# Will this change to a Trainium2 kernel pass its check?

The kernel runs 3 model parts in a row (llama1b, internvit, internlm) on the 8 cores of one Trainium2 chip. It is written with Tile and Bass and kept as a source tree under src/, which a build step joins into one file. The check builds it, runs it in the instruction-level simulator with the race detector on, and compares the outputs with a reference. The source before the change passes.

## The change

~~~diff
--- a/src/common/banks.py
+++ b/src/common/banks.py
@@ -8,7 +8,9 @@
         self.ring, self.n = [Bank(self.tensor[:, i, :]) for i in range(8)], 0
     def next(self, lane):
         b = self.ring[self.n % 8]
+        assert b.free != "held", f"bank {self.n % 8} is taken again before its reader is known"
         self.n += 1
         lane.wait(b.free)
+        b.free = "held"
         return b
 
--- a/src/common/sections.py
+++ b/src/common/sections.py
@@ -13,7 +13,7 @@
         wide = [*placed, e.banks.tensor[:], *(e.stream.tensors[s][:] for s in sorted(e.stream.touched))]
         for lane in e.lanes:
             if lane.count > before[lane.name]:
-                end = Gate(e.tc, f"{name}_{lane.name}", placed if lane is e.pool else wide)
+                end = Gate(e.tc, f"{name}_{lane.name}", [] if lane is e.pool else wide)
                 lane.wait((lane.sem, lane.count))
                 lane.eng.sem_inc(end.sem, 1)
                 done[end.raise_by(1)] = end.tensors
--- a/src/internvit/attention.py
+++ b/src/internvit/attention.py
@@ -1,15 +1,20 @@
 from src.common.names import AF, AXIS, OP
 def scores(e, u):
-    nc, a, pe, dve = e.nc, e.arena, e.pe, e.dve
+    nc, a, pe = e.nc, e.arena, e.pe
     here = slice(128 * u, 128 * u + 128)
-    top = a.small2[:, 16 + 4 * (u % 2) : 20 + 4 * (u % 2)]
+    e.at["scores2", u] = []
     pe.wait(*(e.at["qkv2", i, u0] for i in (0, 1) for u0 in (0, 2)))
-    dve.wait(e.at.get(("maxT2", u - 2)), e.at.get(("max2", u - 2)))
     for hs, lo, hi in (([0], 0, 512), ([1], 0, 512), ([0, 1], 512, 640)):
         b, w = e.banks.next(pe), hi - lo
         for i, h in enumerate(hs):
             ins = nc.tensor.matmul(out=b.f[:, i * w : (i + 1) * w], lhsT=a.q2T[:, h, here], rhs=a.k2T[:, h, lo:hi], start=True, stop=True)
-        dve.wait(pe.mark(ins))
+        e.at["scores2", u].append((b, pe.mark(ins), hs, lo, w))
+def maxima(e, u):
+    nc, a, dve = e.nc, e.arena, e.dve
+    top = a.small2[:, 16 + 4 * (u % 2) : 20 + 4 * (u % 2)]
+    dve.wait(e.at.get(("maxT2", u - 2)), e.at.get(("max2", u - 2)))
+    for b, m, hs, lo, w in e.at["scores2", u]:
+        dve.wait(m)
         at = (2 if lo else 0) + hs[0]
         b.free = dve.mark(nc.vector.tensor_reduce(out=top[:, at : at + len(hs)], in_=b.f[:, 0 : len(hs) * w].rearrange("p (h n) -> p h n", n=w), axis=AXIS.X, op=OP.max, negate=True))
     dve.wait(b.free, e.at["maxT", 5])
@@ -63,7 +68,7 @@
     for q in range(2):
         b = e.banks.next(pe)
         m = e.at["part2", u, "pe"] = pe.mark(nc.tensor.matmul(out=b.f[:], lhsT=a.mix2T[:, u % 2], rhs=wo[:, 512 * q : 512 * q + 512], start=True, stop=True))
-        lane, copy = e.act, nc.scalar.copy
+        lane, copy = ((e.act, nc.scalar.copy), (e.dve, nc.vector.tensor_copy))[q]
         lane.wait(m)
         b.free = e.at["part2", u, q] = lane.mark(copy(out=a.part2[:, u, 512 * q : 512 * q + 512], in_=b.f[:]))
 def send(e, lo, hi):
--- a/src/internvit/mlp.py
+++ b/src/internvit/mlp.py
@@ -28,7 +28,7 @@
     w = view(e.stream.tensor("w2_down"), [4, 1024])
     pe.wait(e.at["fold", 1], e.at["gelu", min(u, 1), 3])
     part = a.partM[:, (4, 0, 1, 2, 3)[u], :]
-    free = [e.at["r4", "sent"], e.at["r5", "sent"], e.at["values2", 4]]
+    free = [e.at["values2", 4]] if u == 0 else [e.at["r5", "sent"], e.at["r6", "sent"]]
     for q in range(2):
         b = e.banks.next(pe)
         for j in range(4):
--- a/src/llama/attention.py
+++ b/src/llama/attention.py
@@ -1,9 +1,7 @@
 from src.common.names import AF, AXIS, OP
 def scores(e, t):
-    nc, a, pe, dve = e.nc, e.arena, e.pe, e.dve
+    nc, a, pe = e.nc, e.arena, e.pe
     here, n = slice(128 * t, 128 * t + 128), 128 * (t + 1)
-    z = a.z[:, t % 2, :, 64]
-    top = a.small[:, 24 + 8 * (t % 2) : 32 + 8 * (t % 2)]
     pe.wait(e.at["heads", t], e.at["mask"])
     main = min(n, 512)
     per = 512 // main
@@ -11,7 +9,7 @@
     if n > 512:
         tail = n - 512
         groups += [(list(range(h, h + 512 // tail)), 512, n) for h in range(0, 4, 512 // tail)]
-    dve.wait(e.at.get(("maxT", t - 2)))
+    e.at["scores", t] = []
     for hs, lo, hi in groups:
         b, w = e.banks.next(pe), hi - lo
         for i, h in enumerate(hs):
@@ -20,10 +18,18 @@
             ins = nc.tensor.matmul(out=o, lhsT=a.qT[:, h, here], rhs=a.kT[:, lo:hi], start=True, stop=not last)
             if last:
                 ins = nc.tensor.matmul(out=o[:, w - 128 : w], lhsT=a.ident[:], rhs=a.mask[:], start=False, stop=True)
-        dve.wait(pe.mark(ins))
-        dst = z[:, hs[0] : hs[-1] + 1] if n <= 512 else top[:, (4 if lo else 0) + hs[0] : (4 if lo else 0) + hs[-1] + 1]
+        e.at["scores", t].append((b, pe.mark(ins), hs, lo, w))
+def maxima(e, t):
+    nc, a, dve = e.nc, e.arena, e.dve
+    z, top = a.z[:, t % 2, :, 64], a.small[:, 24 + 8 * (t % 2) : 32 + 8 * (t % 2)]
+    wide = t > 3
+    dve.wait(e.at.get(("maxT", t - 2)))
+    for b, m, hs, lo, w in e.at["scores", t]:
+        dve.wait(m)
+        at = (4 if lo else 0) + hs[0]
+        dst = top[:, at : at + len(hs)] if wide else z[:, hs[0] : hs[-1] + 1]
         b.free = dve.mark(nc.vector.tensor_reduce(out=dst, in_=b.f[:, 0 : len(hs) * w].rearrange("p (h n) -> p h n", n=w), axis=AXIS.X, op=OP.max, negate=True))
-    if n > 512:
+    if wide:
         dve.wait(b.free)
         dve.mark(nc.vector.tensor_tensor(out=z, in0=top[:, 0:4], in1=top[:, 4:8], op=OP.min))
     e.at["max", t] = (dve.sem, dve.count)
--- a/src/llama/tail.py
+++ b/src/llama/tail.py
@@ -37,7 +37,7 @@
 def sum_right(e, q):
     nc, a, dve = e.nc, e.arena, e.dve
     cols = slice(512 * (q % 2), 512 * (q % 2) + 512)
-    got = lambda i: e.at[{0: "r0", 1: "r0", 2: "r2", 3: "r2", 4: "r4", 5: "r5", 6: "r5"}[i], "got"]
+    got = lambda i: e.at[{0: "r0", 1: "r0", 2: "r2", 3: "r2", 4: "r4", 5: "r5", 6: "r6"}[i], "got"]
     b = e.banks.next(e.pe)
     pieces = [(0, a.recvR[:, 0, cols], got(0))] if q < 2 else [(t, a.recvR[:, t + 1, cols], got(t + 1)) for t in range(6)]
     dve.wait(rows.gather(e, b, pieces))
--- a/src/schedule.py
+++ b/src/schedule.py
@@ -13,13 +13,13 @@
 from src.internvit import plan as iv_plan
 from src.internvit import tail as iv_tail
 from src.llama import attention, front, middle, mlp, plan, tail
-STEPS = {"F": front.turn, "Q": front.project, "R": front.rotary, "H": front.heads, "S": attention.scores, "M": attention.max_rows,
+STEPS = {"F": front.turn, "Q": front.project, "R": front.rotary, "H": front.heads, "S": attention.scores, "D": attention.maxima, "M": attention.max_rows,
          "T": attention.weights, "V": attention.values, "X": attention.mix_columns, "W": attention.output}
-FIRST = "F0 F1 Q0 R0 F2 Q1 R1 H0 Q2 R2 H1 S0 M0 S1 H2 T0 M1 S2 V0 T1 X0 M2 V1 W0 T2 X1 W1 V2 X2 W2"
-SECOND = "F3 F4 Q3 R3 F5 Q4 R4 H3 Q5 R5 H4 S3 H5 M3 S4 T3 M4 V3 T4 X3 A0 S5 W3 V4 M5 X4 B0 T5 W4 V5 X5 W5"
-IV = {"S": iv_attention.scores, "M": iv_attention.max_rows, "T": iv_attention.weights, "V": iv_attention.values, "X": iv_attention.mix_columns, "W": iv_attention.output,
+FIRST = "F0 Q0 R0 F1 Q1 R1 F2 H0 S0 D0 Q2 R2 H1 M0 S1 D1 T0 H2 S2 V0 X0 D2 M1 T1 W0 V1 X1 M2 T2 W1 V2 X2 F3 W2"
+SECOND = "F4 Q3 R3 F5 Q4 R4 A0 H3 Q5 R5 S3 D3 B0 H4 M3 T3 H5 S4 V3 X3 D4 W3 M4 T4 S5 V4 X4 D5 W4 M5 T5 V5 X5 W5"
+IV = {"S": iv_attention.scores, "D": iv_attention.maxima, "M": iv_attention.max_rows, "T": iv_attention.weights, "V": iv_attention.values, "X": iv_attention.mix_columns, "W": iv_attention.output,
       "R": tail.right, "N": iv_middle.norm, "P": iv_middle.spread}
-ATTEND = "S0 S1 M0 R4 T0 M1 V0 T1 X0 S2 W0 V1 M2 X1 T2 W1 S3 V2 X2 M3 W2 T3 N0 S4 V3 X3 M4 W3 T4 P0 V4 X4 W4 R5"
+ATTEND = "S0 D0 S1 D1 M0 R4 T0 M1 S2 V0 X0 D2 T1 W0 S3 M2 V1 X1 D3 T2 W1 S4 M3 V2 X2 D4 T3 W2 N0 M4 V3 X3 T4 W3 P0 V4 X4 W4 R5 R6"
 def run(tc, ins, outs):
     e = Env(tc, ins, outs)
     nc, a = tc.nc, e.arena
@@ -39,18 +39,19 @@
             if u % 2 == 0:
                 iv_mlp.send(e, u - 1, u + 1)
     store(e, pid, 0, y0)
-    with section(e, "internlm"):
+    with section(e, "internlm_up"):
         lm_mlp.up(e, 0)
         iv_tail.run(e, 1)
         iv_tail.run(e, 2)
         e.exchange.to_rank0("y1", y1, a.y1[0:112, :], [y1, a.y1], [e.at["y1", i] for i in range(3)])
+    store(e, pid, 1, y1)
+    with section(e, "internlm_down"):
         lm_mlp.up(e, 1)
         lm_mlp.down(e, 0)
         lm_mlp.down(e, 1)
         lm_mlp.rows_out(e, 0)
         lm_mlp.rows_out(e, 1)
         e.exchange.to_rank0("y2", y2, a.y2[16:32, :], [y2, a.y2], [e.at["y2", side, q] for side in range(2) for q in range(2)])
-    store(e, pid, 1, y1)
     nc.sync.dma_start(out=outs[2][:, :].rearrange("(c i) n -> c i n", i=16), in_=y2[0:6], cond=pid < 1)
 def llama_attention(e, pid):
     e.stream.want(*plan.loads(e.ins), *iv_plan.loads(e.ins), *lm_plan.loads(e.ins))
@@ -111,8 +112,8 @@
     tail.sum_left(e, 1)
     iv_front.norm(e, 1)
     tail.right(e, 1)
+    iv_front.spread(e, 1)
     tail.send_right(e, 0, 2)
-    iv_front.spread(e, 1)
     tail.right(e, 2)
     tail.right(e, 3)
     tail.send_right(e, 2, 4)
@@ -122,27 +123,23 @@
     iv_front.value_rows(e)
     for step in ATTEND.split():
         IV[step[0]](e, int(step[1]))
-        if step == "R4":
-            tail.send_right(e, 4, 5)
-        if step == "W0":
-            iv_attention.send(e, 0, 1)
-        if step == "W2":
-            iv_attention.send(e, 1, 3)
-        if step == "W4":
-            e.stream.release("w2_qkvo", e.at["part2", 4, "pe"], e.at["qkv2", 1])
-            iv_attention.send(e, 3, 5)
-            e.exchange.credit("part2 free", [a.h3Tb[:]], [e.at[o, "sent"] for o in ("o20", "o21", "o23")])
+        if step in ("R4", "R5", "R6"):
+            i = int(step[1])
+            tail.send_right(e, i, i + 1)
+        if step in ("W0", "W2", "W4"):
+            u = int(step[1])
+            iv_attention.send(e, max(u - 1, 0), u + 1)
+    e.stream.release("w2_qkvo", e.at["part2", 4, "pe"], e.at["qkv2", 1])
+    e.exchange.credit("part2 free", [a.h3Tb[:]], [e.at[o, "sent"] for o in ("o20", "o21", "o23")])
+    e.exchange.credit("hid free", [a.h4T[:], a.recv4[:]], [e.at["down"]])
 def internvit_middle(e, y0):
     a = e.arena
     iv_middle.norm(e, 1)
     iv_mlp.up(e, 0)
     e.nc.scalar.preload_act_table_set("natural_log_exp_and_others")
-    tail.right(e, 6)
+    iv_middle.spread(e, 1)
     for j in range(0, 8, 2):
-        e.stream.release(("w_down", j), e.at["down"])
-    tail.send_right(e, 5, 7)
-    e.exchange.credit("hid free", [a.h4T[:], a.recv4[:]], [e.at["down"]])
-    iv_middle.spread(e, 1)
+        e.stream.release(("w_down", j), e.at["down"], e.at["h31", "got"])
     iv_mlp.down(e, 0)
     iv_mlp.send(e, 0, 1)
     for q in (2, 3, 0, 1):
~~~

## Review

The change alters bank handout, section gates, the step order of both attentions, exchange sends and the partM guard. This read is to show how src/schedule.py orders the sections and steps before the change.

~~~text
$ cat -n src/schedule.py | sed -n '1,80p'
1	from src.common import consts
2	from src.common.env import Env
3	from src.common.names import BF
4	from src.common.sections import section
5	from src.common.rows import first_row
6	from src.internlm import front as lm_front
7	from src.internlm import mlp as lm_mlp
8	from src.internlm import plan as lm_plan
9	from src.internvit import attention as iv_attention
10	from src.internvit import front as iv_front
11	from src.internvit import middle as iv_middle
12	from src.internvit import mlp as iv_mlp
13	from src.internvit import plan as iv_plan
14	from src.internvit import tail as iv_tail
15	from src.llama import attention, front, middle, mlp, plan, tail
16	STEPS = {"F": front.turn, "Q": front.project, "R": front.rotary, "H": front.heads, "S": attention.scores, "M": attention.max_rows,
17	         "T": attention.weights, "V": attention.values, "X": attention.mix_columns, "W": attention.output}
18	FIRST = "F0 F1 Q0 R0 F2 Q1 R1 H0 Q2 R2 H1 S0 M0 S1 H2 T0 M1 S2 V0 T1 X0 M2 V1 W0 T2 X1 W1 V2 X2 W2"
19	SECOND = "F3 F4 Q3 R3 F5 Q4 R4 H3 Q5 R5 H4 S3 H5 M3 S4 T3 M4 V3 T4 X3 A0 S5 W3 V4 M5 X4 B0 T5 W4 V5 X5 W5"
20	IV = {"S": iv_attention.scores, "M": iv_attention.max_rows, "T": iv_attention.weights, "V": iv_attention.values, "X": iv_attention.mix_columns, "W": iv_attention.output,
21	      "R": tail.right, "N": iv_middle.norm, "P": iv_middle.spread}
22	ATTEND = "S0 S1 M0 R4 T0 M1 V0 T1 X0 S2 W0 V1 M2 X1 T2 W1 S3 V2 X2 M3 W2 T3 N0 S4 V3 X3 M4 W3 T4 P0 V4 X4 W4 R5"
23	def run(tc, ins, outs):
24	    e = Env(tc, ins, outs)
25	    nc, a = tc.nc, e.arena
26	    pid = nc.sync.partition_id()
27	    y0, y1, y2 = (nc.dram_tensor(n, s, BF) for n, s in (("y0_all", [8, 112, 2048]), ("y1_all", [8, 112, 1024]), ("y2_all", [8, 16, 2048])))
28	    with section(e, "llama"):
29	        llama_attention(e, pid)
30	        llama_mlp(e)
31	    with section(e, "internvit"):
32	        internvit_attention(e)
33	        internvit_middle(e, y0)
34	    with section(e, "internvit_mlp"):
35	        iv_mlp.up(e, 1)
36	        e.nc.scalar.preload_act_table_set("silu_and_others")
37	        for u in range(1, 5):
38	            iv_mlp.down(e, u)
39	            if u % 2 == 0:
40	                iv_mlp.send(e, u - 1, u + 1)
41	    store(e, pid, 0, y0)
42	    with section(e, "internlm"):
43	        lm_mlp.up(e, 0)
44	        iv_tail.run(e, 1)
45	        iv_tail.run(e, 2)
46	        e.exchange.to_rank0("y1", y1, a.y1[0:112, :], [y1, a.y1], [e.at["y1", i] for i in range(3)])
47	        lm_mlp.up(e, 1)
48	        lm_mlp.down(e, 0)
49	        lm_mlp.down(e, 1)
50	        lm_mlp.rows_out(e, 0)
51	        lm_mlp.rows_out(e, 1)
52	        e.exchange.to_rank0("y2", y2, a.y2[16:32, :], [y2, a.y2], [e.at["y2", side, q] for side in range(2) for q in range(2)])
53	    store(e, pid, 1, y1)
54	    nc.sync.dma_start(out=outs[2][:, :].rearrange("(c i) n -> c i n", i=16), in_=y2[0:6], cond=pid < 1)
55	def llama_attention(e, pid):
56	    e.stream.want(*plan.loads(e.ins), *iv_plan.loads(e.ins), *lm_plan.loads(e.ins))
57	    consts.load_gains(e, ["llama1b_g_a"], e.nc.scalar)
58	    front.trig(e, 0)
59	    e.nc.scalar.preload_act_table_set("natural_log_exp_and_others")
60	    front.trig(e, 1)
61	    consts.fill(e)
62	    front.trig(e, 2)
63	    for step in FIRST.split():
64	        STEPS[step[0]](e, int(step[1]))
65	        if step == "F1":
66	            consts.load_biases(e)
67	            consts.load_gains(e, [n for n in consts.GAINS if n != "llama1b_g_a"], e.nc.sync)
68	        if step in ("F0", "F1", "F2"):
69	            front.trig(e, 3 + int(step[1]))
70	    middle.own(e, pid)
71	    consts.turn_biases(e)
72	    for step in SECOND.split():
73	        if step == "A0":
74	            middle.residual(e, 0)
75	        elif step == "B0":
76	            middle.spread(e, 0)
77	        else:
78	            STEPS[step[0]](e, int(step[1]))
79	    through = [(lane.sem, lane.count) for lane in (e.pe, e.act, e.dve, e.pool)]
80	    e.stream.join(12, *through)
~~~

The first part of src/schedule.py gave the old section order. This read is to show which gates, tensors and waits src/common/sections.py sets at a section's end.

~~~text
$ cat -n src/common/sections.py | sed -n '1,60p'
1	from contextlib import contextmanager
2	from src.common.lanes import Gate
3	@contextmanager
4	def section(e, name):
5	    before = {lane.name: lane.count for lane in e.lanes}
6	    e.gates.clear()
7	    e.stream.touched.clear()
8	    e.arena.touched.clear()
9	    done = {}
10	    with e.tc.tile_critical(name=name, done=done):
11	        yield
12	        placed = [t[:] for t in e.arena.touched.values()]
13	        wide = [*placed, e.banks.tensor[:], *(e.stream.tensors[s][:] for s in sorted(e.stream.touched))]
14	        for lane in e.lanes:
15	            if lane.count > before[lane.name]:
16	                end = Gate(e.tc, f"{name}_{lane.name}", placed if lane is e.pool else wide)
17	                lane.wait((lane.sem, lane.count))
18	                lane.eng.sem_inc(end.sem, 1)
19	                done[end.raise_by(1)] = end.tensors
20	        for g in e.gates:
21	            if all(lane.seen.get(g.sem.num, 0) < g.count for lane in e.lanes):
22	                done[g.sem, g.count] = [t[:] for t in g.tensors]
~~~

Which files make up src and which lie there for placement, exchange and lanes?

~~~text
$ wc -l src/*
    1 src/NAME
  206 src/build.py
   88 src/common/arena.py
   13 src/common/banks.py
   61 src/common/consts.py
   21 src/common/env.py
   44 src/common/exchange.py
   18 src/common/lanes.py
    8 src/common/names.py
    7 src/common/norm.py
   24 src/common/rows.py
   22 src/common/sections.py
   11 src/common/shards.py
   30 src/common/stream.py
   30 src/internlm/front.py
   57 src/internlm/mlp.py
   11 src/internlm/plan.py
   72 src/internvit/attention.py
   70 src/internvit/front.py
   27 src/internvit/middle.py
   47 src/internvit/mlp.py
   35 src/internvit/norms.py
   25 src/internvit/plan.py
   14 src/internvit/tail.py
   90 src/llama/attention.py
   74 src/llama/front.py
   59 src/llama/middle.py
   41 src/llama/mlp.py
   24 src/llama/plan.py
   47 src/llama/tail.py
    6 src/main.py
  160 src/schedule.py
 1443 total
~~~

sections.py lines 14 to 19 build one Gate per lane that moved, and the change leaves the pool's Gate without tensors. Where does arena.py place each tile?

~~~text
$ cat -n src/common/arena.py | sed -n '1,80p'
1	from math import prod
2	from src.common.names import BF, F32
3	SLOT, SLOTS = 8192, 12
4	TOP = SLOT * SLOTS
5	PLAN = {
6	    "ident": (TOP, [128, 128], BF),
7	    "mask": (TOP + 256, [128, 128], BF),
8	    "pick": (TOP + 512, [128, 208], BF),
9	    "cols": (TOP + 928, [128, 8], F32),
10	    "gains": (TOP + 960, [128, 80], BF),
11	    "z": (TOP + 1312, [128, 2, 4, 65], BF),
12	    "small": (TOP + 2368, [128, 48], F32),
13	    "eps": (TOP + 2560, [128, 1], F32),
14	    "small2": (TOP + 112832, [128, 64], F32),
15	    "ones": (TOP + 113088, [128, 112], BF),
16	    "x1": (TOP + 2592, [128, 2048], F32),
17	    "own": (TOP + 10784, [128, 2048], BF),
18	    "y0": (TOP + 10784, [128, 2048], BF),
19	    "xn": (TOP + 14880, [128, 2048], BF),
20	    "junk": (TOP + 14880, [128, 2048], BF),
21	    "xn2": (TOP + 14880, [128, 1024], BF),
22	    "brow": (TOP + 16928, [33, 1024], BF),
23	    "hs": (TOP + 18976, [128, 2, 16, 48], BF),
24	    "vecrows": (TOP + 18976, [128, 128], BF),
25	    "hs2a": (TOP + 18976, [128, 8, 32], BF),
26	    "hs2b": (TOP + 19488, [128, 8, 48], BF),
27	    "hs3a": (TOP + 20256, [128, 8, 16], BF),
28	    "hs3b": (TOP + 20512, [128, 8, 64], BF),
29	    "hs4": (TOP + 21536, [128, 16, 16], BF),
30	    "hTA": (TOP + 22048, [128, 8, 768], BF),
31	    "silu": (TOP + 34336, [128, 2, 384], F32),
32	    "pT": (TOP + 37408, [128, 2, 6, 4, 128], BF),
33	    "part": (TOP + 49696, [128, 3, 2048], BF),
34	    "recvA": (TOP + 61984, [128, 3, 2048], BF),
35	    "recvB": (TOP + 74272, [128, 3, 2048], BF),
36	    "xT": (TOP + 86560, [128, 2, 16, 128], BF),
37	    "qT": (TOP + 94752, [128, 4, 768], BF),
38	    "kT": (TOP + 100896, [128, 768], BF),
39	    "v": (TOP + 102432, [128, 6, 65], BF),
40	    "qk": (TOP + 103232, [128, 2, 5, 64], F32),
41	    "rot_a": (TOP + 105792, [128, 5, 64], F32),
42	    "rot_b": (TOP + 107072, [128, 5, 64], F32),
43	    "turned": (TOP + 108352, [128, 2, 5, 64], BF),
44	    "trig": (TOP + 109632, [128, 3, 6, 32], BF),
45	    "mix": (TOP + 110784, [128, 2, 4, 64], BF),
46	    "mixT": (TOP + 111808, [128, 2, 2, 128], BF),
47	    "hTB": (TOP + 37408, [128, 8, 768], BF),
48	    "hid": (TOP + 49696, [128, 8, 768], BF),
49	    "partL": (TOP + 61984, [128, 5, 1024], BF),
50	    "recvL": (TOP + 72224, [128, 5, 1024], BF),
51	    "recvR": (TOP + 22048, [128, 7, 1024], BF),
52	    "flat": (TOP + 91680, [128, 1024], BF),
53	    "h2Ta": (TOP + 36384, [128, 8, 256], BF),
54	    "h2Tb": (TOP + 40480, [128, 8, 384], BF),
55	    "v2": (TOP + 46624, [128, 5, 2, 65], BF),
56	    "v2T": (TOP + 47936, [128, 640], BF),
57	    "mix2": (TOP + 47936, [128, 2, 128], BF),
58	    "mix2T": (TOP + 48448, [128, 2, 128], BF),
59	    "q2T": (TOP + 82464, [128, 2, 640], BF),
60	    "k2T": (TOP + 85024, [128, 2, 640], BF),
61	    "p2T": (TOP + 66080, [128, 2, 10, 128], BF),
62	    "part2": (TOP + 36384, [128, 5, 1024], BF),
63	    "recv2": (TOP + 72224, [128, 5, 1024], BF),
64	    "x1b": (TOP + 87584, [128, 1024], F32),
65	    "h3Ta": (TOP + 93728, [128, 8, 128], BF),
66	    "h3Tb": (TOP + 36384, [128, 8, 512], BF),
67	    "hid2": (TOP + 82464, [128, 4, 640], BF),
68	    "recvM": (TOP + 46624, [128, 1, 1024], BF),
69	    "partM": (TOP + 61984, [128, 5, 1024], BF),
70	    "y1": (TOP + 91680, [128, 1024], BF),
71	    "h4T": (TOP + 49696, [128, 8, 256], BF),
72	    "recv4": (TOP + 53792, [128, 2, 1024], BF),
73	    "part4": (TOP + 57888, [128, 2048], BF),
74	    "hid3T": (TOP + 22048, [128, 8, 96], BF),
75	    "silu3": (TOP + 23584, [128, 2, 384], F32),
76	    "y2": (TOP + 2592, [128, 2048], BF),
77	}
78	LATE = (TOP + 96448, TOP + 104640)
79	END = max(at + (4 if dt is F32 else 2) * prod(shape[1:]) for at, shape, dt in PLAN.values())
80	class Arena:
~~~

The file list shows src/common/exchange.py with 44 lines. Which semaphores do the sends and credits use?

~~~text
$ cat -n src/common/exchange.py | sed -n '1,44p'
1	from concourse.replica_groups import get_cc_xor_peer_info
2	from src.common.names import ALL
3	ARRIVALS = 3 * 16 + 4 * 8
4	class Exchange:
5	    def __init__(self, e):
6	        self.e, self.first = e, True
7	    def send(self, name, out, src, tensors, after, repeat=None, rearrange=None, **sizes):
8	        e = self.e
9	        got, sent = e.gate("got_" + name, tensors[:1]), e.gate("sent_" + name, tensors[1:])
10	        e.pool.wait(*after)
11	        extra = dict(bir_kernel_barrier=ALL) if self.first else {}
12	        self.first = False
13	        kind = dict(repeat=repeat) if repeat else dict(rearrange=rearrange)
14	        e.nc.gpsimd.remote_dma_broadcast_einops(out, src, remote_sem=got.sem, local_sem=sent.sem, sizes=sizes or None, **kind, **extra)
15	        e.at[name, "got"] = got.raise_by(16)
16	        e.at[name, "sent"] = sent.raise_by(e.nc.gpsimd.remote_dma_broadcast_local_sem_inc)
17	    def credit(self, name, buffers, after):
18	        e = self.e
19	        gate, sent = e.gate("credit_" + name, []), e.gate("said_" + name, [])
20	        e.pool.wait(*after)
21	        word = e.nc.gpsimd.remote_sem_update_broadcast(gate.sem, sent.sem, replica_group_size=8, release=buffers)
22	        e.at[name] = gate.raise_by(word.ins.remote_sem_inc())
23	        e.at[name, "sent"] = sent.raise_by(word.ins.local_sem_inc())
24	    def to_rank0(self, name, out, src, tensors, after):
25	        e, g = self.e, self.e.nc.gpsimd
26	        got, sent = e.gate("got_" + name, tensors[:1]), e.gate("sent_" + name, tensors[1:])
27	        e.pool.wait(*after)
28	        for arm in g.switch_core_id(n=512):
29	            rank = arm.logical % 8
30	            if rank:
31	                to = get_cc_xor_peer_info(arm.logical, rank, node_id_4=arm.node_id_4)
32	                engines = bin(to.peer_dma_mask).count("1")
33	                assert engines == (16 if rank < 4 else 8)
34	                g.remote_dma(out[rank], src, got.sem, sent.sem, pid=to.peer_pid, routing_id=to.peer_routing_id, dma_engine_mask=to.peer_dma_mask)
35	                g.sem_inc(got.sem, ARRIVALS)
36	                if engines < 16:
37	                    g.sem_inc(sent.sem, 16 - engines)
38	            else:
39	                g.sem_inc(sent.sem, 16)
40	        e.at[name, "got"], e.at[name, "sent"] = got.raise_by(ARRIVALS), sent.raise_by(16)
41	        own = e.gate("own_" + name, tensors)
42	        e.act.wait(*after)
43	        e.nc.scalar.dma_start(out=out[0], in_=src).then_inc(own.sem, 16)
44	        e.at[name, "own"] = own.raise_by(16)
~~~

The file list shows src/llama/tail.py with 47 lines. Which names r0 to r6 are sent by send_right and read by sum_right?

~~~text
$ cat -n src/llama/tail.py | sed -n '1,47p'
1	from src.common import rows
2	from src.common.names import OP
3	from src.llama import mlp
4	PIECE_SLOT = (0, 1, 2, 3, 0, 0, 1)
5	def left(e, t):
6	    a = e.arena
7	    for q in range(2):
8	        e.at["left", t, q] = mlp.down(e, t, q, a.partL[:, t - 1, 512 * q : 512 * q + 512])
9	def send_left(e, half):
10	    a = e.arena
11	    lo, hi = ((0, 2), (2, 5))[half]
12	    e.exchange.send(f"l{half}", a.recvL[:, lo:hi, :], a.partL[:, lo:hi, :], [a.recvL, a.partL], [e.at["left", hi, q] for q in range(2)], rearrange="R (S i) t n -> S (R i) t n", i=16)
13	def clear(e):
14	    e.pool.wait(e.at["columns", 1])
15	    e.at["y0 clear"] = e.pool.mark(e.nc.gpsimd.memset(e.arena.y0[32:64, 0:1024], 0.0))
16	    e.pool.wait(e.at["y0 clear"])
17	def sum_left(e, half):
18	    nc, a, dve = e.nc, e.arena, e.dve
19	    dve.wait(e.at["y0 clear"])
20	    rw = slice(64 * half, 64 * half + 48)
21	    for q in range(2):
22	        cols = slice(512 * q, 512 * q + 512)
23	        b = e.banks.next(e.pe)
24	        dve.wait(rows.gather(e, b, [(t, a.recvL[:, t - 1, cols], e.at[f"l{half}", "got"]) for t in ((1, 2), (3, 4, 5))[half]]))
25	        b.free = e.at["y0", half, q] = dve.mark(nc.vector.tensor_tensor(out=a.y0[rw, cols], in0=b.f[rw, :], in1=a.x1[rw, cols], op=OP.add))
26	def right(e, i):
27	    a = e.arena
28	    t, side, slot = max(i - 1, 0), min(i, 1), PIECE_SLOT[i]
29	    sent = {0: "l0", 1: "l0", 2: "l1", 3: "l1", 4: "r0", 5: "r4", 6: "r0"}[i]
30	    for q in range(2):
31	        e.at["right", i, q] = mlp.down(e, t, 2 * side + q, a.partL[:, slot, 512 * q : 512 * q + 512], [e.at[sent, "sent"]])
32	def send_right(e, lo, hi):
33	    a = e.arena
34	    s = PIECE_SLOT[lo]
35	    after = [e.at["right", hi - 1, q] for q in range(2)] + [e.at["l1", "got"]]
36	    e.exchange.send(f"r{lo}", a.recvR[:, lo:hi, :], a.partL[:, s : s + hi - lo, :], [a.recvR, a.partL], after, rearrange="R (S i) t n -> S (R i) t n", i=16)
37	def sum_right(e, q):
38	    nc, a, dve = e.nc, e.arena, e.dve
39	    cols = slice(512 * (q % 2), 512 * (q % 2) + 512)
40	    got = lambda i: e.at[{0: "r0", 1: "r0", 2: "r2", 3: "r2", 4: "r4", 5: "r5", 6: "r5"}[i], "got"]
41	    b = e.banks.next(e.pe)
42	    pieces = [(0, a.recvR[:, 0, cols], got(0))] if q < 2 else [(t, a.recvR[:, t + 1, cols], got(t + 1)) for t in range(6)]
43	    dve.wait(rows.gather(e, b, pieces))
44	    n = 16 if q < 2 else 112
45	    out = slice(512 * q, 512 * q + 512)
46	    dve.wait(e.at["normed2", 0], e.at["normed2", 1])
47	    b.free = e.at["y0_all"] = dve.mark(nc.vector.tensor_tensor(out=a.y0[0:n, out], in0=b.f[0:n, :], in1=a.x1[0:n, out], op=OP.add))
~~~

The file list shows src/internvit/attention.py with 72 lines. Which tiles are shared by pairs of steps, and which waits guard them?

~~~text
$ cat -n src/internvit/attention.py | sed -n '1,72p'
1	from src.common.names import AF, AXIS, OP
2	def scores(e, u):
3	    nc, a, pe, dve = e.nc, e.arena, e.pe, e.dve
4	    here = slice(128 * u, 128 * u + 128)
5	    top = a.small2[:, 16 + 4 * (u % 2) : 20 + 4 * (u % 2)]
6	    pe.wait(*(e.at["qkv2", i, u0] for i in (0, 1) for u0 in (0, 2)))
7	    dve.wait(e.at.get(("maxT2", u - 2)), e.at.get(("max2", u - 2)))
8	    for hs, lo, hi in (([0], 0, 512), ([1], 0, 512), ([0, 1], 512, 640)):
9	        b, w = e.banks.next(pe), hi - lo
10	        for i, h in enumerate(hs):
11	            ins = nc.tensor.matmul(out=b.f[:, i * w : (i + 1) * w], lhsT=a.q2T[:, h, here], rhs=a.k2T[:, h, lo:hi], start=True, stop=True)
12	        dve.wait(pe.mark(ins))
13	        at = (2 if lo else 0) + hs[0]
14	        b.free = dve.mark(nc.vector.tensor_reduce(out=top[:, at : at + len(hs)], in_=b.f[:, 0 : len(hs) * w].rearrange("p (h n) -> p h n", n=w), axis=AXIS.X, op=OP.max, negate=True))
15	    dve.wait(b.free, e.at["maxT", 5])
16	    e.at["max2", u] = dve.mark(nc.vector.tensor_tensor(out=a.z[:, u % 2, 0:2, 64], in0=top[:, 0:2], in1=top[:, 2:4], op=OP.min))
17	def max_rows(e, u):
18	    nc, a, pe, act = e.nc, e.arena, e.pe, e.act
19	    b = e.banks.next(pe)
20	    pe.wait(e.at["max2", u])
21	    for h in range(2):
22	        ins = nc.tensor.transpose(out=b.b[0:65, 128 * h : 128 * h + 128], in_=a.z[:, u % 2, h, :], identity=a.ident[:])
23	    e.at["maxT2", u] = pe.mark(ins)
24	    act.wait(e.at["maxT2", u])
25	    b.free = e.at["row2", u] = act.mark(nc.scalar.copy(out=a.q2T[64:65, :, 128 * u : 128 * u + 128], in_=b.b[64:65, 0:256].rearrange("p (h n) -> p h n", h=2)))
26	def weights(e, u):
27	    nc, a, pe, act = e.nc, e.arena, e.pe, e.act
28	    here = slice(128 * u, 128 * u + 128)
29	    pe.wait(e.at["row2", u])
30	    act.wait(e.at.get(("values2", u - 2)), e.at["r2", "sent"])
31	    for b0 in range(0, 10, 4):
32	        b, n = e.banks.next(pe), min(4, 10 - b0)
33	        for i in range(n):
34	            h, r = divmod(b0 + i, 5)
35	            ins = nc.tensor.matmul(out=b.f[:, 128 * i : 128 * i + 128], lhsT=a.k2T[:, h, 128 * r : 128 * r + 128], rhs=a.q2T[:, h, here], start=True, stop=True)
36	        e.at["weights2", u] = pe.mark(ins)
37	        act.wait(e.at["weights2", u])
38	        b.free = e.at["exp2", u] = act.mark(nc.scalar.activation(out=a.p2T[:, u % 2, b0 : b0 + n], in_=b.f[:, 0 : 128 * n].rearrange("p (b n) -> p b n", n=128), func=AF.Exp, scale=0.125))
39	def values(e, u):
40	    nc, a, pe, dve = e.nc, e.arena, e.pe, e.dve
41	    b = e.banks.next(pe)
42	    pe.wait(e.at["exp2", u], e.at["v2"])
43	    for h in range(2):
44	        for r in range(5):
45	            ins = nc.tensor.matmul(out=b.f[:, 65 * h : 65 * h + 65], lhsT=a.p2T[:, u % 2, 5 * h + r, :], rhs=a.v2[:, r, h, :], start=r == 0, stop=r == 4)
46	    e.at["values2", u] = pe.mark(ins)
47	    o = b.f[:, 0:130].rearrange("p (h n) -> p h n", h=2)
48	    inv = a.small2[:, 24 + 2 * (u % 2) : 26 + 2 * (u % 2)].unsqueeze(2)
49	    dve.wait(e.at["values2", u], e.at.get(("mix2", u - 2)))
50	    dve.wait(dve.mark(nc.vector.reciprocal(out=inv, in_=o[:, :, 64:65])), e.at.get(("mixT2", u - 2)), e.at["v2T"])
51	    b.free = e.at["mix2", u] = dve.mark(nc.vector.tensor_tensor(out=a.mix2[:, u % 2].rearrange("p (h n) -> p h n", h=2), in0=o[:, :, 0:64], in1=inv.broadcast_to([128, 2, 64]), op=OP.mult))
52	def mix_columns(e, u):
53	    nc, a, pe, dve = e.nc, e.arena, e.pe, e.dve
54	    b = e.banks.next(pe)
55	    pe.wait(e.at["mix2", u])
56	    e.at["mixT2", u] = pe.mark(nc.tensor.transpose(out=b.b[:, 0:128], in_=a.mix2[:, u % 2], identity=a.ident[:]))
57	    dve.wait(e.at["mixT2", u], e.at.get(("part2", u - 2, "pe")))
58	    b.free = e.at["mixed2", u] = dve.mark(nc.vector.tensor_copy(out=a.mix2T[:, u % 2], in_=b.b[:, 0:128]))
59	def output(e, u):
60	    nc, a, pe = e.nc, e.arena, e.pe
61	    wo = e.stream.tensor("w2_qkvo")[:, 3072:4096]
62	    pe.wait(e.at["mixed2", u], e.at["fold", 0])
63	    for q in range(2):
64	        b = e.banks.next(pe)
65	        m = e.at["part2", u, "pe"] = pe.mark(nc.tensor.matmul(out=b.f[:], lhsT=a.mix2T[:, u % 2], rhs=wo[:, 512 * q : 512 * q + 512], start=True, stop=True))
66	        lane, copy = e.act, nc.scalar.copy
67	        lane.wait(m)
68	        b.free = e.at["part2", u, q] = lane.mark(copy(out=a.part2[:, u, 512 * q : 512 * q + 512], in_=b.f[:]))
69	def send(e, lo, hi):
70	    a = e.arena
71	    after = [e.at["part2", hi - 1, q] for q in range(2)] + [e.at["h21", "got"]]
72	    e.exchange.send(f"o2{lo}", a.recv2[:, lo:hi, :], a.part2[:, lo:hi, :], [a.recv2, a.part2], after, rearrange="R (S i) t n -> S (R i) t n", i=16)
~~~

The file list shows src/llama/attention.py with 90 lines. Which tiles are shared by pairs of steps there, and which waits guard them?

~~~text
$ cat -n src/llama/attention.py | sed -n '1,80p'
1	from src.common.names import AF, AXIS, OP
2	def scores(e, t):
3	    nc, a, pe, dve = e.nc, e.arena, e.pe, e.dve
4	    here, n = slice(128 * t, 128 * t + 128), 128 * (t + 1)
5	    z = a.z[:, t % 2, :, 64]
6	    top = a.small[:, 24 + 8 * (t % 2) : 32 + 8 * (t % 2)]
7	    pe.wait(e.at["heads", t], e.at["mask"])
8	    main = min(n, 512)
9	    per = 512 // main
10	    groups = [(list(range(h, h + per)), 0, main) for h in range(0, 4, per)]
11	    if n > 512:
12	        tail = n - 512
13	        groups += [(list(range(h, h + 512 // tail)), 512, n) for h in range(0, 4, 512 // tail)]
14	    dve.wait(e.at.get(("maxT", t - 2)))
15	    for hs, lo, hi in groups:
16	        b, w = e.banks.next(pe), hi - lo
17	        for i, h in enumerate(hs):
18	            o = b.f[:, i * w : (i + 1) * w]
19	            last = hi == n
20	            ins = nc.tensor.matmul(out=o, lhsT=a.qT[:, h, here], rhs=a.kT[:, lo:hi], start=True, stop=not last)
21	            if last:
22	                ins = nc.tensor.matmul(out=o[:, w - 128 : w], lhsT=a.ident[:], rhs=a.mask[:], start=False, stop=True)
23	        dve.wait(pe.mark(ins))
24	        dst = z[:, hs[0] : hs[-1] + 1] if n <= 512 else top[:, (4 if lo else 0) + hs[0] : (4 if lo else 0) + hs[-1] + 1]
25	        b.free = dve.mark(nc.vector.tensor_reduce(out=dst, in_=b.f[:, 0 : len(hs) * w].rearrange("p (h n) -> p h n", n=w), axis=AXIS.X, op=OP.max, negate=True))
26	    if n > 512:
27	        dve.wait(b.free)
28	        dve.mark(nc.vector.tensor_tensor(out=z, in0=top[:, 0:4], in1=top[:, 4:8], op=OP.min))
29	    e.at["max", t] = (dve.sem, dve.count)
30	def max_rows(e, t):
31	    nc, a, pe, act = e.nc, e.arena, e.pe, e.act
32	    b = e.banks.next(pe)
33	    pe.wait(e.at["max", t])
34	    for h in range(4):
35	        ins = nc.tensor.transpose(out=b.b[0:65, 128 * h : 128 * h + 128], in_=a.z[:, t % 2, h, :], identity=a.ident[:])
36	    e.at["maxT", t] = pe.mark(ins)
37	    act.wait(e.at["maxT", t], e.at["max", t])
38	    b.free = e.at["row", t] = act.mark(nc.scalar.copy(out=a.qT[64:65, :, 128 * t : 128 * t + 128], in_=b.b[64:65, 0:512].rearrange("p (h n) -> p h n", h=4)))
39	def weights(e, t):
40	    nc, a, pe, act = e.nc, e.arena, e.pe, e.act
41	    here = slice(128 * t, 128 * t + 128)
42	    pe.wait(e.at["row", t])
43	    act.wait(e.at.get(("values", t - 2)))
44	    for r in range(t + 1):
45	        b = e.banks.next(pe)
46	        ins = nc.tensor.matmul(out=b.f[:], lhsT=a.kT[:, 128 * r : 128 * r + 128], rhs=a.qT[:, :, here], start=True, stop=r < t)
47	        if r == t:
48	            ins = nc.tensor.matmul(out=b.f[:], lhsT=a.mask[:], rhs=a.ident[:].unsqueeze(1).broadcast_to([128, 4, 128]), start=False, stop=True)
49	        act.wait(pe.mark(ins))
50	        b.free = e.at["exp", t, r] = act.mark(nc.scalar.activation(out=a.pT[:, t % 2, r], in_=b.f[:].rearrange("p (h n) -> p h n", h=4), func=AF.Exp, scale=0.125))
51	def values(e, t):
52	    nc, a, pe, dve = e.nc, e.arena, e.pe, e.dve
53	    b = e.banks.next(pe)
54	    pe.wait(e.at["exp", t, t])
55	    for h in range(4):
56	        for r in range(t + 1):
57	            ins = nc.tensor.matmul(out=b.f[:, 65 * h : 65 * h + 65], lhsT=a.pT[:, t % 2, r, h, :], rhs=a.v[:, r, :], start=r == 0, stop=r == t)
58	    e.at["values", t] = pe.mark(ins)
59	    o = b.f[:, 0:260].rearrange("p (h n) -> p h n", h=4)
60	    inv = a.small[:, 16 + 4 * (t % 2) : 20 + 4 * (t % 2)].unsqueeze(2)
61	    dve.wait(e.at["values", t], e.at.get(("mix", t - 2)))
62	    dve.wait(dve.mark(nc.vector.reciprocal(out=inv, in_=o[:, :, 64:65])), e.at.get(("mixT", t - 2)))
63	    b.free = e.at["mix", t] = dve.mark(nc.vector.tensor_tensor(out=a.mix[:, t % 2], in0=o[:, :, 0:64], in1=inv.broadcast_to([128, 4, 64]), op=OP.mult))
64	def mix_columns(e, t):
65	    nc, a, pe, dve = e.nc, e.arena, e.pe, e.dve
66	    b = e.banks.next(pe)
67	    pe.wait(e.at["mix", t])
68	    for j in range(2):
69	        ins = nc.tensor.transpose(out=b.b[:, 128 * j : 128 * j + 128], in_=a.mix[:, t % 2, 2 * j : 2 * j + 2, :], identity=a.ident[:])
70	    e.at["mixT", t] = pe.mark(ins)
71	    dve.wait(e.at["mixT", t], e.at.get(("part", t - 2, "pe")))
72	    b.free = e.at["mixed", t] = dve.mark(nc.vector.tensor_copy(out=a.mixT[:, t % 2], in_=b.b[:, 0:256].rearrange("p (j n) -> p j n", j=2)))
73	def output(e, t):
74	    nc, a, pe = e.nc, e.arena, e.pe
75	    wo = e.stream.tensor("w_o")[:].rearrange("p (j n) -> p j n", j=2)
76	    part = a.part[:, t % 3, :]
77	    pe.wait(e.at["mixed", t], e.stream.mark["w_o"])
78	    for q in range(4):
79	        b = e.banks.next(pe)
80	        for j in range(2):
~~~

Printed offsets: partL and partM both start at TOP+61984 with 2048 bytes a piece, p2T spans 5120 bytes from TOP+66080. The partM guard is per piece after the change: u 0 waits for values2 4, later u for r5 and r6 sent. Which lane waits on that list in internvit/mlp.py, and which sends follow?

~~~text
$ cat -n src/internvit/mlp.py | sed -n '1,47p'
1	from src.common import consts
2	from src.common.names import AF
3	from src.llama.plan import view
4	def up(e, i):
5	    nc, a, pe, act = e.nc, e.arena, e.pe, e.act
6	    hT, per = (a.h3Tb, 64) if i else (a.h3Ta, 16)
7	    w = view(e.stream.tensor("w2_up"), [8, 512])
8	    pe.wait(e.at[f"h3{i}", "got"], e.stream.mark["w2_up"])
9	    bias = consts.bias(e, "internvit_b_up")
10	    for j in range(4):
11	        if i or j == 0:
12	            b = e.banks.next(pe)
13	        o = b.f[:] if i else b.f[:, 128 * j : 128 * j + 128]
14	        for k in range(8):
15	            ins = nc.tensor.matmul(out=o, lhsT=w[:, k, 128 * j : 128 * j + 128], rhs=hT[:, :, per * k : per * k + per], start=k == 0, stop=k == 7)
16	        m = pe.mark(ins)
17	        if i or j == 3:
18	            act.wait(m)
19	            act.wait(e.at["weights2", 4])
20	            for jj in [j] if i else range(4):
21	                src = b.f[:] if i else b.f[:, 128 * jj : 128 * jj + 128]
22	                dst = a.hid2[:, jj, 128 * i : 128 * i + 8 * per].rearrange("p (u r i) -> p r u i", r=8, i=16)
23	                b.free = e.at["gelu", i, jj] = act.mark(nc.scalar.activation(out=dst, in_=src.rearrange("p (r u i) -> p r u i", r=8, i=16), func=AF.Gelu_apprx_tanh, bias=bias[:, jj : jj + 1]))
24	    if i:
25	        e.stream.release("w2_up", m)
26	def down(e, u):
27	    nc, a, pe = e.nc, e.arena, e.pe
28	    w = view(e.stream.tensor("w2_down"), [4, 1024])
29	    pe.wait(e.at["fold", 1], e.at["gelu", min(u, 1), 3])
30	    part = a.partM[:, (4, 0, 1, 2, 3)[u], :]
31	    free = [e.at["r4", "sent"], e.at["r5", "sent"], e.at["values2", 4]]
32	    for q in range(2):
33	        b = e.banks.next(pe)
34	        for j in range(4):
35	            ins = nc.tensor.matmul(out=b.f[:], lhsT=a.hid2[:, j, 128 * u : 128 * u + 128], rhs=w[:, j, 512 * q : 512 * q + 512], start=j == 0, stop=j == 3)
36	        m = pe.mark(ins)
37	        lane, copy = ((e.act, nc.scalar.copy), (e.dve, nc.vector.tensor_copy))[q]
38	        lane.wait(m, *free)
39	        b.free = e.at["down2", u, q] = lane.mark(copy(out=part[:, 512 * q : 512 * q + 512], in_=b.f[:]))
40	    if u == 4:
41	        e.stream.release("w2_down", m)
42	def send(e, lo, hi):
43	    a = e.arena
44	    s = (4, 0, 1, 2, 3)[lo]
45	    recv, at = (a.recv2, lo) if lo else (a.recvM, 0)
46	    after = [e.at["down2", hi - 1, q] for q in range(2)] + [e.at["h31", "got"] if lo else None]
47	    e.exchange.send(f"m{lo}", recv[:, at : at + hi - lo, :], a.partM[:, s : s + hi - lo, :], [recv, a.partM], after, rearrange="R (S i) t n -> S (R i) t n", i=16)
~~~

The e.at.get waits in both attentions find earlier steps in the new strings (D t after M t-2, X t after W t-2). Open: pool gate, held banks, r5 and r6 sent. Which memset does the pool do in internlm/mlp.py?

~~~text
$ cat -n src/internlm/mlp.py | sed -n '1,57p'
1	from src.common import rows
2	from src.common.names import AF, OP
3	from src.llama.plan import view
4	def up(e, half):
5	    nc, a, pe, act, dve = e.nc, e.arena, e.pe, e.act, e.dve
6	    pe.wait(e.at["h4", "got"])
7	    banks = []
8	    for c in ("gate", "up"):
9	        b = e.banks.next(pe)
10	        for j in range(4):
11	            for k in range(16):
12	                key = ("w3", c, k // 4)
13	                if j == 0:
14	                    pe.wait(e.stream.mark[key])
15	                w = view(e.stream.tensor(key), [4, 1024])[:, k % 4, 512 * half + 128 * j : 512 * half + 128 * j + 128]
16	                ins = nc.tensor.matmul(out=b.f[:, 96 * j : 96 * j + 96], lhsT=w, rhs=a.h4T[:, 0:6, 16 * k : 16 * k + 16], start=k == 0, stop=k == 15)
17	        banks.append((b, pe.mark(ins)))
18	    if half:
19	        for c in ("gate", "up"):
20	            for s in range(4):
21	                e.stream.release(("w3", c, s), banks[1][1])
22	    (bg, mg), (bu, mu) = banks
23	    act.wait(mg)
24	    bg.free = act.mark(nc.scalar.activation(out=a.silu3[:, half], in_=bg.f[:, 0:384], func=AF.Silu))
25	    dve.wait(mu, bg.free)
26	    bu.free = e.at["hid3", half] = dve.mark(nc.vector.tensor_tensor(out=a.hid3T[:, 4 * half : 4 * half + 4, :], in0=bu.f[:, 0:384].rearrange("p (j n) -> p j n", j=4), in1=a.silu3[:, half].rearrange("p (j n) -> p j n", j=4), op=OP.mult))
27	def clear(e):
28	    e.pool.wait(e.at["down"])
29	    e.at["part4"] = e.pool.mark(e.nc.gpsimd.memset(e.arena.part4[96:128, :], 0.0))
30	    e.pool.wait(e.at["part4"])
31	def down(e, side):
32	    nc, a, pe = e.nc, e.arena, e.pe
33	    pe.wait(e.at["hid3", 0], e.at["hid3", 1])
34	    marks = []
35	    for q in (2 * side, 2 * side + 1):
36	        b = e.banks.next(pe)
37	        for j in range(8):
38	            key = ("w3", "down", j // 2)
39	            pe.wait(e.stream.mark[key])
40	            w = view(e.stream.tensor(key), [2, 2048])[:, j % 2, 512 * q : 512 * q + 512]
41	            ins = nc.tensor.matmul(out=b.f[0:96, :], lhsT=a.hid3T[:, j, :], rhs=w, start=j == 0, stop=j == 7)
42	        m = pe.mark(ins)
43	        lane, copy = ((e.act, nc.scalar.copy), (e.dve, nc.vector.tensor_copy))[q % 2]
44	        lane.wait(m, e.at["part4"])
45	        b.free = lane.mark(copy(out=a.part4[0:96, 512 * q : 512 * q + 512], in_=b.f[0:96, :]))
46	        marks.append(b.free)
47	    cols = slice(1024 * side, 1024 * side + 1024)
48	    e.exchange.send(f"d4{side}", a.recv4[:, side, :], a.part4[:, cols], [a.recv4, a.part4], marks, rearrange="R (S i) n -> S (R i) n", i=16)
49	def rows_out(e, side):
50	    nc, a = e.nc, e.arena
51	    for q in range(2):
52	        cols = slice(512 * q, 512 * q + 512)
53	        b = e.banks.next(e.pe)
54	        m = rows.gather(e, b, [(1, a.recv4[:, side, cols], e.at[f"d4{side}", "got"])], [(a.ident[0:32, 0:32], a.y1[0:32, cols])])
55	        lane, copy = ((e.act, nc.scalar.copy), (e.dve, nc.vector.tensor_copy))[q]
56	        lane.wait(m, e.at["y0_all"])
57	        b.free = e.at["y2", side, q] = lane.mark(copy(out=a.y2[0:32, 1024 * side + 512 * q : 1024 * side + 512 * q + 512], in_=b.f[0:32, :]))
~~~

Does fold in internvit/plan.py take a bank and set free?

~~~text
$ cat -n src/internvit/plan.py | sed -n '1,25p'
1	from src.common.names import OP
2	from src.llama.plan import blocks, features, view
3	def loads(ins):
4	    nm = lambda s: ins["internvit_" + s]
5	    return [
6	        ("w2_qkvo", lambda s: [*((view(s, [8, 384])[:, :, 128 * i : 128 * i + 128], features(nm("w_" + c)[:, :], 8)) for i, c in enumerate("qkv")), (s[:, 3072:4096], nm("w_o")[:, :])]),
7	        ("w2_up", lambda s: [(view(s, [8, 512]), features(nm("w_up")[:, :], 8))]),
8	        ("w2_down", lambda s: [(view(s, [4, 1024]), blocks(nm("w_down")[:, :]))]),
9	    ]
10	def fold(e, i, free):
11	    nc, a, pool = e.nc, e.arena, e.pool
12	    ls, b, key = (("ls_a", "b_o", "w2_qkvo"), ("ls_m", "b_down", "w2_down"))[i]
13	    gate = e.gate(ls, [a.flat, a.brow])
14	    row = a.brow[32 * i : 32 * i + 1, :]
15	    e.sp.wait(*free)
16	    nc.sync.dma_start(out=a.flat[:], in_=e.ins["internvit_" + ls][:].unsqueeze(0).broadcast_to([128, 1024])).then_inc(gate.sem, 16)
17	    gate.raise_by(16)
18	    nc.sync.dma_start(out=row, in_=e.ins["internvit_" + b][:].unsqueeze(0)).then_inc(gate.sem, 16)
19	    pool.wait(gate.raise_by(16), e.stream.mark[key])
20	    w = e.stream.tensor(key)
21	    w = w[:, 3072:4096].unsqueeze(1) if i == 0 else view(w, [4, 1024])
22	    n = w.shape[1]
23	    pool.wait(pool.mark(nc.gpsimd.tensor_tensor(out=w, in0=w, in1=a.flat[:].unsqueeze(1).broadcast_to([128, n, 1024]), op=OP.mult)))
24	    e.at["fold", i] = pool.mark(nc.gpsimd.tensor_tensor(out=row, in0=row, in1=a.flat[32 * i : 32 * i + 1, :], op=OP.mult))
25	    pool.wait(e.at["fold", i])
~~~

fold takes no bank. flat and y1 share TOP+91680, the pool reads flat. What does run in internvit/tail.py wait for?

~~~text
$ cat -n src/internvit/tail.py | sed -n '1,14p'
1	from src.common import rows
2	from src.common.names import OP
3	def run(e, i):
4	    nc, a, pe, dve = e.nc, e.arena, e.pe, e.dve
5	    rw, pieces = ((slice(0, 32), [(0, "m0")]), (slice(32, 64), [(1, "m1")]), (slice(64, 112), [(2, "m1"), (3, "m3"), (4, "m3")]))[i]
6	    n = rw.stop
7	    pe.wait(e.at["fold", 1])
8	    for q in range(2):
9	        cols = slice(512 * q, 512 * q + 512)
10	        b = e.banks.next(pe)
11	        base = [(a.ones[32:33, 0:n], a.brow[32:33, cols])]
12	        recv = a.recv2 if i else a.recvM
13	        dve.wait(rows.gather(e, b, [(u + 1, recv[:, u, cols], e.at[name, "got"]) for u, name in pieces], base), e.at["x1b", 1])
14	        b.free = e.at["y1", i] = dve.mark(nc.vector.tensor_tensor(out=a.y1[rw, cols], in0=b.f[rw, :], in1=a.x1b[rw, cols], op=OP.add))
~~~

run in internvit/tail.py waits on PE for fold 1 (line 7) and on DVE for the gather, so y1 is written after the pool has read flat. How Tile treats an empty list stays unread. Does the changed kernel pass the check?

## Verdict

1. The change defers the maxima, splits internlm, empties the pool's gate, splits r5 into r5 and r6, and moves sends, credits and guards.
2. Banks: S5 takes 6, V4 and X4 one each, so 8 are out before D5. S4 V3 X3 takes 7; the vision strings reach 6. The assert stays quiet.
3. Order: D t finds maxT t-2 in all strings, X t finds W t-2, T t finds V t-2. S stands before M on PE.
4. partM: piece 4 (TOP+70176) meets p2T, which ends at TOP+71200; values2 4 guards it, and l1 sent was waited in right(2). Pieces 0 and 1 wait for r5 and r6 sent. Pieces 2 and 3 follow r2 sent through weights line 30 and values2 4.
5. r6 reads partL 1 after r0 sent; sum_right waits for r6 got.
6. Pool gate, the weightiest risk: part4 is waited at internlm/mlp.py line 44, flat and brow through fold 1, y0 clear in sum_left. Tile's handling of an empty list was not read, but credit gates already carry one.
7. Likely outcome: passes.

Forecast: passes.

## The check

~~~text
tile_stack_llama1b_internvit_internlm.py: 30 modules, 1278 lines
Relative error of output 0 in the simulator: 4.035e-03
Relative error of output 1 in the simulator: 5.367e-03
Relative error of output 2 in the simulator: 6.607e-03
1 passed
~~~

## What the pass rests on

The kernel passed, with errors of 4.035e-03, 5.367e-03 and 6.607e-03. The change split the old r5 send in two, and sum_right got a new wait for r6. Does the race detector report piece 6 of recvR when only that wait is taken away?

In src/llama/tail.py line 40 the entry 6 makes the tensor engine wait for the arrival of r6 before gather reads recvR piece 6. The old send r5 carried pieces 5 and 6, so its arrival covered both; the split leaves piece 6 to r6 alone. With the entry set to r5, nothing read in the section orders the peers' writes of piece 6 before the matmul of sum_right(2) or sum_right(3). The detector should report a race between the remote write and the matmul, even if the bytes arrive in time.

~~~diff
--- a/src/llama/tail.py
+++ b/src/llama/tail.py
@@ -37,7 +37,7 @@
 def sum_right(e, q):
     nc, a, dve = e.nc, e.arena, e.dve
     cols = slice(512 * (q % 2), 512 * (q % 2) + 512)
-    got = lambda i: e.at[{0: "r0", 1: "r0", 2: "r2", 3: "r2", 4: "r4", 5: "r5", 6: "r6"}[i], "got"]
+    got = lambda i: e.at[{0: "r0", 1: "r0", 2: "r2", 3: "r2", 4: "r4", 5: "r5", 6: "r5"}[i], "got"]
     b = e.banks.next(e.pe)
     pieces = [(0, a.recvR[:, 0, cols], got(0))] if q < 2 else [(t, a.recvR[:, t + 1, cols], got(t + 1)) for t in range(6)]
     dve.wait(rows.gather(e, b, pieces))
~~~

The likely result is a data race: RaceCondition on recvR between the remote write of send r6 and a tensor engine matmul from gather in src/common/rows.py line 12, called by sum_right.

~~~text
tile_stack_llama1b_internvit_internlm.py: 30 modules, 1278 lines
E   concourse.bass_interp.WorkerRaceCondition: Worker process crashed during simulation: 2 (exit code 1), 3 (exit code 1), 4 (exit code 1), 5 (exit code 1), 6 (exit code 1), 7 (exit code 1), 8 (exit code 1)
E   Worker 2 raised bass_rust.RaceCondition: Multi-core race on timed_kernel/recvR_153: prior op issued by core 1, current op issued by core 1 (detected on core 1)
E   READ(timed_kernel/recvR_153) without proper synchronization with prior op WRITE(timed_kernel/recvR_153) that updates got_r6 to 2, but this READ only waited on got_r6 >= 0.
E   Prior Instruction I-3004 :  PL RemoteDMABroadcastHostgenTriggerAnt wait:S[dve]>=194 out=[dt.bfloat16@timed_kernel/recvR_153_set+6144:[[7168, 128], [1, 1024]]] in=[dt.bfloat16@timed_kernel/partL_151_set+1024:[[5120, 128], [1, 1024]]] contiguous_bytes=2048 remote_sem=198 remote_sem_name=got_r6 local_sem_update=SyncUpdate(sync_type='semaphore', id=199, ant_name='sent_r6', update_mode='sem-add-imm', update_value=16, update_reg=None) src_stride_d=4194304 src_stride_i=262144 src_stride_j=0 dst_stride_s=4194304 dst_stride_i=262144 dst_stride_j=0 dim_i=16 dim_j=1 dst_shared=False cce=0 cce_dtype=0 replica_group_size=8 port_peer_only=False  layer=timed_kernel
E   Current Instruction I-3140 :  PE Matmult out=[dt.float32@banks_set+3072:[[4096, 112], [1, 512]]] in=[dt.bfloat16@timed_kernel/recvR_153_set+6144:[[7168, 128], [1, 512]], dt.bfloat16@timed_kernel/pick_110_set:[[208, 128], [1, 112]]] start_tensor_calc=False stop_tensor_calc=True tile_size=(128, 128) tile_position=(0, 0)  update:S[pe]++1 layer=timed_kernel
E   Prior WRITE AP: PhysicalAccessPattern(ap=[[7168, 16], [1, 1024]], offset=120832, dtype=dt.bfloat16, dynamic_ap_info=None, memref='timed_kernel/recvR_153', memsetref='timed_kernel/recvR_153_set', shape_register=None, bass_ap=None)
E   Current READ AP: PhysicalAccessPattern(ap=[[7168, 128], [1, 512]], offset=6144, dtype=dt.bfloat16, dynamic_ap_info=None, memref='timed_kernel/recvR_153', memsetref='timed_kernel/recvR_153_set', shape_register=None, bass_ap=None)
E   Shadow view of prior WRITE:1755
E   Shadow view of current READ:1853
E   Prior Instruction Traceback:
E     File "test_sim_stack_llama1b_internvit_internlm.py", line 1161, in test_tile_stack_llama1b_internvit_internlm
E       _rtest()
E     File "test_sim_stack_llama1b_internvit_internlm.py", line 867, in test_tile_stack_llama1b_internvit_internlm
E       _ret = tile_stack_llama1b_internvit_internlm_kernel(tc, ins, outs)
E     File "src/main.py:6, in tile_stack_llama1b_internvit_internlm_kernel
E       schedule__run(tc, ins, outs)
E     File "src/schedule.py:32, in schedule__run
E       schedule__internvit_attention(e)
E     File "src/schedule.py:128, in schedule__internvit_attention
E       llama_tail__send_right(e, i, i + 1)
E     File "src/llama/tail.py:36, in llama_tail__send_right
E       e.exchange.send(f"r{lo}", a.recvR[:, lo:hi, :], a.partL[:, s : s + hi - lo, :], [a.recvR, a.partL], after, rearrange="R (S i) t n -> S (R i) t n", i=16)
E     File "src/common/exchange.py:14, in send
E       e.nc.gpsimd.remote_dma_broadcast_einops(out, src, remote_sem=got.sem, local_sem=sent.sem, sizes=sizes or None, **kind, **extra)
E     File "concourse/bass.py", line 830, in remote_dma_broadcast_einops
E   Current Instruction Traceback:
E     File "test_sim_stack_llama1b_internvit_internlm.py", line 1161, in test_tile_stack_llama1b_internvit_internlm
E       _rtest()
E     File "test_sim_stack_llama1b_internvit_internlm.py", line 867, in test_tile_stack_llama1b_internvit_internlm
E       _ret = tile_stack_llama1b_internvit_internlm_kernel(tc, ins, outs)
E     File "src/main.py:6, in tile_stack_llama1b_internvit_internlm_kernel
E       schedule__run(tc, ins, outs)
E     File "src/schedule.py:33, in schedule__run
E       schedule__internvit_middle(e, y0)
E     File "src/schedule.py:146, in schedule__internvit_middle
E       llama_tail__sum_right(e, q)
E     File "src/llama/tail.py:43, in llama_tail__sum_right
E       dve.wait(common_rows__gather(e, b, pieces))
E     File "src/common/rows.py:12, in common_rows__gather
E       ins = nc.tensor.matmul(out=bank.f[0:n, :], lhsT=a.pick[:, 96 - r : 96 - r + n], rhs=src, start=i == 0, stop=i == last)
E   caused by RuntimeError: in instruction I-3140: OpDebugInfo(OpDebugInfoData { op_name: None, tensorizer_id: None, filename: Some("tile_stack_llama1b_internvit_internlm.py"), lineno: Some(281), bass_funcname: Some("common_rows__gather"), kernel_name: Some("test_tile_stack_llama1b_internvit_internlm:timed_kernel"), 
E   (The other workers' errors are in this exception's `raised`, and on stderr.)
1 failed
~~~

## Why

The changed kernel passed with the old r5 send split in two: in src/schedule.py, R5 and R6 are each followed by a send_right of one piece, and line 40 of src/llama/tail.py maps piece 6 of recvR to the arrival of r6. With that entry alone set to r5, the run ended in a RaceCondition: the PE matmul at src/common/rows.py line 12 read recvR having waited only on got_r6 >= 0, against the write of send r6. This isolates that one wait; the runs do not isolate the held banks, the pool's empty gate, the step order, the partM guards or the moved credits. In these runs, sum_right held when each piece of recvR was awaited through the send that carried it, and raced when piece 6 was awaited through another send.

Read before the verdict: src/schedule.py:1-80, src/common/sections.py:1-60, src/common/arena.py:1-80, src/common/exchange.py:1-44, src/llama/tail.py:1-47, src/internvit/attention.py:1-72, src/llama/attention.py:1-80, src/internvit/mlp.py:1-47, src/internlm/mlp.py:1-57, src/internvit/plan.py:1-25, src/internvit/tail.py:1-14.
